# Will this change to a Trainium2 kernel pass its check?

The kernel runs 3 model parts in a row (starcoder3, gmlpb, pe) on the 8 cores of one Trainium2 chip. It is written with Tile and Bass and kept as a source tree under src/, which a build step joins into one file. The check builds it, runs it in the instruction-level simulator with the race detector on, and compares the outputs with a reference. The source before the change passes.

## The change

~~~diff
--- a/src/gmlp/enter.py
+++ b/src/gmlp/enter.py
@@ -41,7 +41,7 @@
         for j in range(3):
             c = 1536 * side + 512 * j
             i, ps = s.m["seeded"][j] if side else _seed(s, b, c, ring)
-            pe.wait(s.m["ghT"], s.m["win", b])
+            pe.wait(s.m["ghT"], s.m["win", b, side])
             for k in range(4):
                 for h in (0, 1):
                     last = pe.e.matmul(ps[64 * h : 64 * h + 64, :256], lhsT=s.ghT[:, k], rhs=s.win[b][:, k, c + 256 * h : c + 256 * h + 256], start=False, stop=k == 3)
--- a/src/gmlp/order.py
+++ b/src/gmlp/order.py
@@ -1,43 +1,43 @@
 from src.gmlp import enter, gate, plan, pos
 from src.pe import plan as eplan
 from src.star import down
-from src.star.order import fill, settle
+from src.star.order import fill
 def run(s):
     ring, big, s.down_ring = s.banks.ring(1, 2), s.banks.ring(3, 4, 0), s.banks.ring(5, 6, 7)
     x, ready = s.y0[:64, :512], list(s.m["y0", 0])
     for b in (0, 1):
         enter.norm_in(s, b, x, ready)
-        fill(s, 2)
-        if b == 0:
-            down.own(s, 0, range(4, 5), s.down_ring, s.act)
+        fill(s, 11)
         enter.turn(s, b, ring)
         enter.seed(s, b, big)
+        fill(s, 2)
         enter.project(s, b, big)
         if b == 0:
-            win0_over = (s.pe, s.pe.n)
-            plan.load_win1(s, (2,), s.m["sv"])
+            plan.load_win1(s, 1, (0, 1), [s.m["sv"], (s.pe, s.pe.n)])
+            down.own(s, 0, range(4, 5), s.down_ring, s.act)
         else:
-            eplan.load(s, ("w_o",), s.m["sv"])
-        pos.turn(s, b, ring, s.act)
-        fill(s, 4 if b else 5)
+            down.settle(s)
+            down.send(s, 1, after=s.m["sv"])
+        fill(s, 8)
+        pos.turn(s, b, ring)
+        fill(s, 8)
         gate.mix(s, b, big)
         if b == 0:
-            plan.load_win1(s, (3,), s.m["gate"])
+            plan.load_win1(s, 1, (2, 3), [s.m["gate"]])
+            plan.load_win1(s, 0, range(4), ())
             plan.load_rest1(s)
+            down.send_rows(s, 0, [s.m["gate"]])
+        else:
+            down.send(s, 2, after=s.m["gate"])
         gate.seed(s, b, big, x, ready)
-        fill(s, 3)
+        fill(s, 15)
         out = (s.gX, s.y1)[b]
         ready = gate.leave(s, b, s.banks.ring(1, 2, 3), out)
-        if b == 0:
-            settle(s)
-            down.send_rows(s, 0)
-            s.sp.wait(win0_over, (s.pe, s.pe.n))
-            eplan.load(s, ("w_k", "w_q"), None)
         x = out
-    eplan.load(s, ("w_v",), s.m["gate"])
+    eplan.load(s, ("w_up",), [s.m["gate"]])
     gate.send(s, ready)
-    settle(s)
-    eplan.load(s, ("w_up", "w_down"), s.m["all1", 0])
+    down.settle(s)
+    eplan.load(s, ("w_down",), [s.m["all1", 0]])
     eplan.load_scale(s, s.els, "ls_a", None)
     eplan.load_scale(s, s.elm, "ls_m", None)
     s.m["block1_over"] = [(s.pe, s.pe.n), (s.dve, s.dve.n), (s.act, s.act.n)]
--- a/src/gmlp/plan.py
+++ b/src/gmlp/plan.py
@@ -2,9 +2,8 @@
 from src.common.plan import region
 from src.gmlp.config import N
 def place(s):
-    f, c, a = region(s, "F"), region(s, "C", 6144), region(s, "A")
-    s.win = [f.take("win0", [128, 4, 3072]), a.take("win1", [128, 4, 3072])]
-    s.wout = [c.take("wout0", [128, 12, 512]), a.take("wout1", [128, 12, 512])]
+    s.win = [region(s, "F").take(f"win{b}", [128, 4, 3072]) for b in (0, 1)]
+    s.wout = [region(s, "C", 6144).take("wout0", [128, 12, 512]), region(s, "E", 15360).take("wout1", [128, 12, 512])]
     d = region(s, "D")
     s.wpos_raw = d.take("wpos_raw", [128, 4, 512])
     old = region(s, "G", s.xown_byte)
@@ -22,7 +21,7 @@
     s.bin_rows, s.bout_rows = [s.rows_a, s.rows_c], [s.rows_a[96:97, :512], s.rows_a[96:97, 512:]]
 def load_first(s, after):
     st, ins = s.stream, s.ins
-    s.m["win", 0] = st.slices(s.win[0], rows(ins[N + "w_in0"]), 1, after)
+    s.m["win", 0, 0] = s.m["win", 0, 1] = st.slices(s.win[0], rows(ins[N + "w_in0"]), 1, after)
     s.m["wout", 0] = st.slices(s.wout[0], rows(ins[N + "w_out0"]), 6)
 def _rows(s, out, b):
     return [s.stream.load(out[32 * i : 32 * i + 1, :], b[i * 1024 : (i + 1) * 1024].unsqueeze(0)) for i in range(3)]
@@ -36,14 +35,13 @@
     s.m["gsbs"] = []
     for b in (0, 1):
         s.m["gsbs"] += [st.load(s.gs[b], ins[N + f"g_s{b}"].partition_broadcast(128)), st.load(s.bs[b], ins[N + f"b_s{b}"].partition_broadcast(128))]
-    load_win1(s, (0, 1), None)
-def load_win1(s, ks, after):
-    s.sp.wait(after)
-    w = rows(s.ins[N + "w_in1"])
+    s.m["wout", 1] = st.slices(s.wout[1], rows(ins[N + "w_out1"]), 6)
+def load_win1(s, side, ks, after):
+    s.sp.wait(*after)
+    w, c = rows(s.ins[N + "w_in1"]), slice(1536 * side, 1536 * side + 1536)
     for k in ks:
-        s.m.setdefault(("win", 1), []).append(s.stream.load(s.win[1][:, k : k + 1], w[:, k : k + 1]))
+        s.m.setdefault(("win", 1, side), []).append(s.stream.load(s.win[1][:, k : k + 1, c], w[:, k : k + 1, c]))
 def load_rest1(s):
     s.m["bin", 1] = _rows(s, s.rows_c, s.ins[N + "b_in1"])
     s.m["wpos", 1] = s.stream.load(s.wpos_raw, rows(s.ins[N + "w_pos1"]), s.m["pos_turned", 0])
-    s.m["wout", 1] = s.stream.slices(s.wout[1], rows(s.ins[N + "w_out1"]), 6)
 
--- a/src/gmlp/pos.py
+++ b/src/gmlp/pos.py
@@ -1,8 +1,9 @@
 from src.common.banks import half
-def turn(s, b, ring, clock):
+def turn(s, b, ring):
     pe, reads = s.pe, []
     s.m["posT", b] = []
     for p in range(4):
+        clock = (s.act, s.dve)[p % 2]
         i, ps = ring.take(pe)
         pe.wait(s.m["wpos", b], s.m["ident"])
         for r in range(4):
--- a/src/pe/mlp.py
+++ b/src/pe/mlp.py
@@ -32,7 +32,7 @@
                 last = pe.e.matmul(ps, lhsT=s.ehid[:, k, t * 128 : (t + 1) * 128], rhs=s.ew["w_down"][:, k, j * 512 : (j + 1) * 512], start=k == 0, stop=k == 3)
             done = pe.mark(last)
             clock = s.dve if t % 2 else s.act
-            clock.wait(done, *s.m["down_over"])
+            clock.wait(done, *s.m["block1_over"])
             out = s.epart[:, t, j * 512 : (j + 1) * 512]
             mark = clock.mark(clock.e.copy(out, ps) if clock is s.act else clock.e.tensor_copy(out, ps))
             ring.give(b, mark)
@@ -42,7 +42,7 @@
     dve = s.dve
     bias = (s.c["ones"][96:97, :48], s.rows_c[96:97, :], s.m["ebd"])
     b, ps, mark = fold_halves(s, s.egot, range(TILES), 512, [s.m["egot", 0], s.m["egot", 1]], ring, bias)
-    dve.wait(mark, s.m["els_m"], s.m["ex2s"], *s.m["down_over"])
+    dve.wait(mark, s.m["els_m"], s.m["ex2s"])
     for j in range(2):
         js = slice(512 * j, 512 * j + 512)
         m = dve.mark(dve.e.tensor_tensor(s.y2[:, js], ps[64 * j : 64 * j + 48, :], s.elm[:, js], ALU.mult))
--- a/src/pe/order.py
+++ b/src/pe/order.py
@@ -2,30 +2,34 @@
 from src.common.kit import ACT
 from src.pe import attend, enter, mlp, out, plan, qkv
 from src.star import down
-from src.star.order import fill, settle
+from src.star.order import fill
 def run(s):
     B = s.banks.ring
+    own = lambda j, ring=s.down_ring, clock=s.act: down.own(s, j, range(5), ring, clock)
     consts.build_late(s)
     s.preload(ACT.Exp)
     qkv.tables(s, B(1, 2))
-    fill(s, 4)
+    fill(s, 31)
+    own(1)
     enter.own_columns(s, s.pid["pool"])
     plan.store_y1(s)
+    down.send(s, 3, after=s.m["all1", 0])
     enter.normalise(s, [B(i) for i in (1, 2, 3, 4)])
-    settle(s)
-    for j in (1, 2, 3, 4):
-        down.send(s, j, after=s.m["all1", 0])
+    down.send(s, 4)
+    fill(s, 5)
     big, small = B(1, 2), B(3, 4)
-    sr, tr, mr = B(6, 7), B(3, 4), B(5)
+    sr, tr, mr = B(0, 7), B(3, 4), B(1)
     k, q = qkv.block(s, "w_k", big), qkv.block(s, "w_q", big)
     qkv.evacuate(s, "w_k", k, big, small)
     v = qkv.block(s, "w_v", big)
     qkv.evacuate(s, "w_q", q, big, small)
     qkv.evacuate(s, "w_v", v, big, small)
+    s.down_ring = B(5, 6, 2)
     for u in range(9):
         if u < 6:
             attend.scores(s, u, sr)
             attend.start(s, u, sr)
+            fill(s, 3)
         if 1 <= u < 7:
             attend.finish(s, u - 1)
         if u == 1:
@@ -37,26 +41,24 @@
     attend.send(s)
     s.preload(ACT.Gelu_apprx_tanh)
     fill(s, 99)
-    s.m["down_over"] = [(s.pe, s.pe.n)]
+    down.settle(s)
     own_ring, out_ring = B(0, 5), B(1, 2)
-    own = lambda j: down.own(s, j, range(5), own_ring, s.act)
-    own(1)
+    own(2, own_ring)
+    down.send_rows(s, 1, [s.m["emixall"]])
+    down.send(s, 5)
+    own(3, own_ring)
     out.weight_sums(s, B(4))
     for t in range(3):
         out.tile(s, t, out_ring)
     out.send_stats(s)
     out.send_x2(s, B(3))
-    own(2)
-    down.send_rows(s, 1)
-    own(3)
+    own(4, own_ring)
     out.statistics(s, [B(6), B(7)])
-    down.send(s, 5, after=s.m["eh2"])
+    down.send_rows(s, 2, [s.m["eh2"]])
     mlp.up(s, B(1, 2, 3, 4))
     out.send_residual(s)
-    own(4)
-    down.send_rows(s, 2)
+    own(5, own_ring)
+    down.send_rows(s, 3)
     mlp.down(s, B(4, 5, 6, 7))
-    own(5)
-    down.send_rows(s, 3)
     mlp.own(s, B(1, 2))
 
--- a/src/pe/plan.py
+++ b/src/pe/plan.py
@@ -1,26 +1,33 @@
 from src.common import softmax
 from src.common.clock import Ring
-from src.common.kit import F32, rows
+from src.common.kit import BF, F32, rows
 from src.common.plan import region
 from src.pe.config import N, T, D, TILES
 def place(s):
-    f, a, c, b = region(s, "F"), region(s, "A"), region(s, "C", 6144), region(s, "B")
-    s.ew = {n: f.take("e" + n, [128, k, m]) for n, k, m in (("w_k", 8, 128), ("w_q", 8, 128), ("w_v", 8, 128), ("w_o", 8, 128), ("w_up", 8, 512), ("w_down", 4, D))}
+    f, a, c, d = region(s, "F"), region(s, "A"), region(s, "C", 6144), region(s, "D")
+    s.ew = {n: a.take("e" + n, [128, k, m]) for n, k, m in (("w_k", 8, 128), ("w_q", 8, 128), ("w_v", 8, 128), ("w_o", 8, 128), ("w_up", 8, 512), ("w_down", 4, D))}
     s.all1 = c.take("all1", [128, 4, 512])
     s.emixall = c.take("emixall", [128, 8, T])
     s.els = c.take("els", [128, 128])
-    s.ehT, s.eh2, s.ex2s = a.take("ehT", [128, 8, T]), a.take("eh2", [128, 8, T]), a.take("ex2s", [48, 8, 128])
-    s.eq, s.ek, s.evT = (a.take(n, [128, T]) for n in ("eq", "ek", "evT"))
-    s.ev = a.take("ev", [128, TILES, 128])
-    s.exn = Ring([a.take(f"exn{i}", [128, 512]) for i in range(3)])
-    s.epT = Ring([a.take(f"epT{i}", [128, TILES, T]) for i in range(2)])
-    s.e_soft = softmax.rings(a, "esm", T)
-    s.emix, s.ehown = a.take("emix", [128, T]), a.take("ehown", [128, T])
-    s.ex2, s.exown = a.take("ex2", [128, TILES, 128]), a.take("exown", [128, TILES, 128])
-    s.ehid = a.take("ehid", [128, 4, T])
-    s.ehn = Ring([a.take(f"ehn{i}", [128, 128]) for i in range(2)])
+    under = lambda x, name, shape, dtype=F32: region(s, "F", x).take(name, shape, dtype)
+    at = a.at_ - a.first
+    s.etmp = Ring([region(s, "A", at + 3072 * i).take(f"etmp{i}", [128, 2, T], F32) for i in range(2)])
+    s.ehT, s.eh2 = a.take("ehT", [128, 8, T]), a.take("eh2", [128, 8, T])
+    s.erows = under(f.at_ - f.first, "erows", [2, 2, T], BF)
+    s.eq, s.ek, s.evT = (f.take(n, [128, T]) for n in ("eq", "ek", "evT"))
+    s.ev = f.take("ev", [128, TILES, 128])
+    s.espread = under(f.at_ - f.first, "espread", [128, 2, T])
+    s.exn = Ring([f.take(f"exn{i}", [128, 512]) for i in range(3)])
+    s.epT = Ring([f.take(f"epT{i}", [128, TILES, T]) for i in range(2)])
+    s.e_soft = softmax.rings(f, "esm", T)
+    s.ewide = [None, under(f.at_ - f.first, "ewide1", [128, TILES, 128], BF)]
+    s.ehown, s.emix = f.take("ehown", [128, T]), f.take("emix", [128, T])
+    s.ex2, s.exown = f.take("ex2", [128, TILES, 128]), f.take("exown", [128, TILES, 128])
+    s.ehid, s.ex2s = f.take("ehid", [128, 4, T]), f.take("ex2s", [48, 8, 128])
+    s.ehn = Ring([f.take(f"ehn{i}", [128, 128]) for i in range(2)])
+    assert f.at_ - f.first <= 24 * 1024
     s.ejunk = region(s, "F", 24 * 1024 + 1792).take("ejunk", [128, 128])
-    s.epart, s.egot, s.y2 = b.take("epart", [128, TILES, D]), b.take("egot", [128, TILES, D]), b.take("y2", [48, D])
+    s.epart, s.egot, s.y2 = d.take("epart", [128, TILES, D]), d.take("egot", [128, TILES, D]), d.take("y2", [48, D])
     s.elm = region(s, "E", 28672).take("elm", [48, D])
     s.ebo = region(s, "F", 24 * 1024 + 1536).take("ebo", [1, 128])
     s.all2 = [s.nc.dram_tensor(f"all2_{h}", [T, 512], s.y2.dtype) for h in range(2)]
@@ -30,13 +37,11 @@
     s.eraw = [g.take(f"eraw{i}", [128, TILES, 32]) for i in range(2)]
     q = region(s, "G", s.xown_byte, s.xown_byte + 4096)
     r = region(s, "G", s.xown_byte + 8192, s.q_byte)
-    s.ewide = [r.take("ewide0", [128, TILES, 128]), region(s, "A", 30592).take("ewide1", [128, TILES, 128])]
+    s.ewide[0] = r.take("ewide0", [128, TILES, 128])
     s.e_rope = [Ring([x.take(f"erope_{n}{i}", [128, T]) for i in range(2)]) for n, x in zip("sab", (q, q, r))]
     s.est, s.egot_st, s.etot = q.take("est", [128, TILES, 2], F32), q.take("egot_st", [128, 8, TILES, 2], F32), q.take("etot", [128, TILES, 2], F32)
-    s.etmp = Ring([region(s, "A", 3072 * i).take(f"etmp{i}", [128, 2, T], F32) for i in range(2)])
-    s.espread = region(s, "A", 17408).take("espread", [128, 2, T], F32)
     s.egb, s.egw, s.evals = q.take("egb", [128, 8, 2]), q.take("egw", [128, 4, 2], F32), q.take("evals", [128, TILES, 2], F32)
-    s.ehilo, s.erows = q.take("ehilo", [128, TILES, 2, 2]), region(s, "A", 14336).take("erows", [2, 2, T])
+    s.ehilo = q.take("ehilo", [128, TILES, 2, 2])
     s.esmall, s.eln = q.take("esmall", [128, 3, TILES], F32), q.take("eln", [128, TILES, 8], F32)
 def load_early(s, after):
     st, ins = s.stream, s.ins
@@ -44,7 +49,7 @@
     s.m["ebo"] = st.load(s.ebo, ins[N + "b_o"].unsqueeze(0))
     s.m["ebd"] = st.load(s.rows_c[96:97, :], ins[N + "b_down"].unsqueeze(0))
 def load(s, names, after):
-    s.sp.wait(after)
+    s.sp.wait(*after)
     for n in names:
         s.m["e", n] = s.stream.slices(s.ew[n], rows(s.ins[N + n]), 8)
 def load_scale(s, out, name, after):
--- a/src/star/down.py
+++ b/src/star/down.py
@@ -2,22 +2,22 @@
 from src.common.kit import ALU, rows
 from src.common.plan import region
 from src.star.config import N, CHUNKS, TILES, D
-GROUPS = ((0, 1), (1, 2), (3, 3))
+SLOTS = 3
 ROWS = ((0, 1), (1, 2), (3, 2), (5, 1))
 def place(s):
-    s.wd = region(s, "B").take("wd", [128, 6, D])
-    e = region(s, "E")
-    one = e.take("part1", [128, TILES, 1024])
+    b = region(s, "B")
+    s.wd = [b.take(f"wd{j}", [128, 6, 512]) for j in range(6)]
     s.bd80 = region(s, "E").take("bd80", [80, D])
-    s.part = [region(s, "E", 10240).take("part0", [128, TILES, 512]), one, e.take("part2", [128, TILES, 1536])]
+    s.part = [region(s, "E", 5120 * (j % SLOTS)).take(f"part{j}", [128, TILES, 512]) for j in range(6)]
     s.got = [region(s, "G", s.xown_byte).take("got0", [128, TILES, 512])]
-    d = region(s, "D")
-    s.got += [d.take(f"got{j}", [128, TILES, 512]) for j in range(1, 6)]
+    s.got += [region(s, "B", 6144 * (j - 1)).take(f"got{j}", [128, TILES, 512]) for j in range(1, 5)]
+    s.got += [region(s, "D", 14336).take("got5", [128, TILES, 512])]
     s.y0 = region(s, "C").take("y0", [80, D])
     s.all0 = [s.nc.dram_tensor(f"all0_{r}", [640, 512 * n], s.y0.dtype) for r, (_, n) in enumerate(ROWS)]
 def load(s, after):
     s.m["bd80"] = s.stream.load(s.bd80, s.ins[N + "b_down"].partition_broadcast(80), after)
-    s.m["wd"] = s.stream.slices(s.wd, rows(s.ins[N + "w_down"]), 1)
+    w = rows(s.ins[N + "w_down"])
+    s.m["wd"] = [s.stream.load(s.wd[j], w[:, :, 512 * j : 512 * j + 512]) for j in range(6)]
 def send_residual(s):
     s.m["x2s"] = s.exchange.scatter("x2", s.x2s, s.x2, "R (S p) i f -> S (i p) R f", [s.m["x2", t] for t in range(TILES)])
     s.m["residual_sent"] = s.exchange.read
@@ -27,33 +27,35 @@
     s.m["x2b"] = s.dve.mark(s.dve.e.tensor_tensor(x, x, s.bd80, ALU.add))
 def partial(s, j, t, ring, clock):
     pe = s.pe
-    g = next(i for i, (f, n) in enumerate(GROUPS) if f <= j < f + n)
-    at = 512 * (j - GROUPS[g][0])
     c = next(i for i, (f, n) in enumerate(CHUNKS) if f <= t < f + n)
     b, ps = ring.take(pe)
-    pe.wait(s.m["hid", c])
+    pe.wait(s.m["hid", c], s.m["wd"][j])
     for k in range(6):
-        pe.wait(s.m["wd"][k])
-        last = pe.e.matmul(ps, lhsT=s.hid[:, k, t * 128 : (t + 1) * 128], rhs=s.wd[:, k, j * 512 : (j + 1) * 512], start=k == 0, stop=k == 5)
+        if k:
+            yield
+        last = pe.e.matmul(ps, lhsT=s.hid[:, k, t * 128 : (t + 1) * 128], rhs=s.wd[j][:, k], start=k == 0, stop=k == 5)
     done = pe.mark(last)
     def empty():
-        over = (s.m["mixall_read"], s.m.get("x2b"), s.m["part_sent", 0] if g == 2 else None)
+        over = (s.m["mixall_read"], s.m.get("x2b"), s.m["part_sent", j - SLOTS] if j >= SLOTS else None)
         clock.wait(done, *over)
-        out = s.part[g][:, t, at : at + 512]
+        out = s.part[j][:, t]
         mark = clock.mark(clock.e.copy(out, ps) if clock is s.act else clock.e.tensor_copy(out, ps))
         ring.give(b, mark)
-        s.m.setdefault(("partial", g), {})[j, t] = mark
-    return empty
+        s.m["partial", j, t] = mark
+    s.unsettled = empty
+    yield
+def settle(s):
+    empty, s.unsettled = s.unsettled, None
+    if empty:
+        empty()
 def send(s, j, t0=0, n=TILES, after=None):
-    g, first = next((i, f) for i, (f, w) in enumerate(GROUPS) if f <= j < f + w)
-    at = slice(512 * (j - first), 512 * (j - first) + 512)
-    marks = [m for (jj, t), m in s.m["partial", g].items() if jj == j and t0 <= t < t0 + n]
+    marks = [s.m["partial", j, t] for t in range(t0, t0 + n)]
     if (j, t0) == (0, 0):
         marks.append(s.exchange.signal("free", [s.m["residual_sent"], *s.m["h_read"]]))
     tiles = slice(t0, t0 + n)
-    mark = s.exchange.scatter(f"dn{j}_{t0}", s.got[j][:, tiles], s.part[g][:, tiles, at], "R (S p) i f -> S (R p) i f", [*marks, after])
+    mark = s.exchange.scatter(f"dn{j}_{t0}", s.got[j][:, tiles], s.part[j][:, tiles], "R (S p) i f -> S (R p) i f", [*marks, after])
     s.m.setdefault(("got", j), []).append(mark)
-    s.m.setdefault(("part_sent", g), []).append(s.exchange.read)
+    s.m.setdefault(("part_sent", j), []).append(s.exchange.read)
 def own(s, j, tiles, ring, clock):
     js, first, rows = slice(j * 512, (j + 1) * 512), 16 * tiles[0], 16 * (tiles[-1] + 1)
     res = s.x2s.rearrange("p R f -> p (R f)")[:rows, js]
@@ -64,9 +66,9 @@
     ring.give(b, done)
     s.m["folded", j] = mark
     s.m["y0", j] = [*s.m.get(("y0", j), []), done]
-def send_rows(s, r):
+def send_rows(s, r, after=()):
     f, w = ROWS[r]
     out = s.all0[r][:, :].rearrange("(i s p) f -> s i p f", s=8, p=16)
-    ready = [m for j in range(f, f + w) for m in s.m["y0", j]]
+    ready = [*(m for j in range(f, f + w) for m in s.m["y0", j]), *after]
     s.m["all0", r] = s.exchange.to_root(f"y0_{r}", lambda rank: [(out[rank], s.y0[:, f * 512 : (f + w) * 512])], ready)
 
--- a/src/star/order.py
+++ b/src/star/order.py
@@ -16,7 +16,7 @@
     fold.build(s)
     qkv.pad_weights(s)
     s.m["half"] = s.pool.mark(s.pool.e.memset(s.half, -0.5))
-    s.turn_ring = B(5, 6, 7)
+    s.turn_ring, s.unsettled = B(5, 6, 7), None
     first.stats(s, 0)
     first.sum_on_act(s, 2)
     first.normalise(s, 0)
@@ -137,27 +137,28 @@
         up.block(s, 1, m, ring)
         if m == 4:
             for t in range(2):
-                down.partial(s, 0, t, s.down_ring, (s.dve, s.act)[t % 2])()
+                _partial(s, t)
             down.send(s, 0, 0, 2)
     up_over = [(s.pe, s.pe.n), (s.act, s.act.n)]
     for t in (2, 3):
-        down.partial(s, 0, t, s.down_ring, (s.dve, s.act)[t % 2])()
+        _partial(s, t)
     down.send(s, 0, 2, 2)
     gplan.load_second(s, up_over, s.m["got", 0])
     eplan.load_early(s, up_over)
-    s.bulk = iter([(0, 4)] + [(j, t) for j in range(1, 6) for t in range(5)])
-    fill(s, 1)
-    settle(s)
-    down.send(s, 0, 4, 1)
-    fill(s, 2)
+    eplan.load(s, ("w_k", "w_q", "w_v", "w_o"), ())
+    s.bulk = _bulk(s)
+    fill(s, 11)
     down.own(s, 0, range(4), s.down_ring, s.act)
+def _partial(s, t):
+    for _ in down.partial(s, 0, t, s.down_ring, (s.dve, s.act)[t % 2]):
+        pass
+    down.settle(s)
+def _bulk(s):
+    for j, t in [(0, 4)] + [(j, t) for j in range(1, 6) for t in range(5)]:
+        down.settle(s)
+        yield from down.partial(s, j, t, s.down_ring, s.act)
 def fill(s, n):
+    down.settle(s)
     for _ in range(n):
-        j, t = next(s.bulk, (None, None))
-        settle(s)
-        if j is None:
-            return
-        s.m["unsettled"] = down.partial(s, j, t, s.down_ring, s.act)
-def settle(s):
-    s.m.pop("unsettled", lambda: None)()
+        next(s.bulk, None)
 
~~~

## Review

The diff drops down.send(s, 0, 4, 1) from src/star/order.py and moves own of column group 0, tile 4, behind load_win1. The question is which calls of send and own and the marks "got" and "part_sent" exist in src/ outside the hunks, and whether another line sends tile 4 of group 0.

~~~text
$ grep -rnE 'down\.send|down\.own|fold_tiles|"got"|part_sent|unsettled|down_over|s\.got\b|"partial"|block1_over|down_ring|mixall_read|emixall' src
src/pe/mlp.py:35:            clock.wait(done, *s.m["down_over"])
src/pe/mlp.py:45:    dve.wait(mark, s.m["els_m"], s.m["ex2s"], *s.m["down_over"])
src/pe/order.py:17:        down.send(s, j, after=s.m["all1", 0])
src/pe/order.py:40:    s.m["down_over"] = [(s.pe, s.pe.n)]
src/pe/order.py:42:    own = lambda j: down.own(s, j, range(5), own_ring, s.act)
src/pe/order.py:50:    down.send_rows(s, 1)
src/pe/order.py:53:    down.send(s, 5, after=s.m["eh2"])
src/pe/order.py:57:    down.send_rows(s, 2)
src/pe/order.py:60:    down.send_rows(s, 3)
src/pe/plan.py:10:    s.emixall = c.take("emixall", [128, 8, T])
src/pe/enter.py:8:    s.pool.wait(s.m["all1", 0], s.m["block1_over"])
src/pe/enter.py:12:    dve.wait(s.m["all1", 0], s.m["block1_over"])
src/pe/enter.py:28:    act.wait(s.m["block1_over"])
src/pe/attend.py:36:    s.m["emixall"] = s.exchange.gather("emix", s.emixall, s.emix, "R p t -> S p R t", [s.m["emix", h] for h in (0, 1)])
src/pe/out.py:11:    pe.wait(s.m["emixall"])
src/pe/out.py:13:        last = pe.e.matmul(o, lhsT=s.emixall[:, k, t * 128 : (t + 1) * 128], rhs=s.ew["w_o"][:, k], start=False, stop=k == 7)
src/gmlp/order.py:6:    ring, big, s.down_ring = s.banks.ring(1, 2), s.banks.ring(3, 4, 0), s.banks.ring(5, 6, 7)
src/gmlp/order.py:12:            down.own(s, 0, range(4, 5), s.down_ring, s.act)
src/gmlp/order.py:33:            down.send_rows(s, 0)
src/gmlp/order.py:43:    s.m["block1_over"] = [(s.pe, s.pe.n), (s.dve, s.dve.n), (s.act, s.act.n)]
src/star/down.py:13:    s.got = [region(s, "G", s.xown_byte).take("got0", [128, TILES, 512])]
src/star/down.py:15:    s.got += [d.take(f"got{j}", [128, TILES, 512]) for j in range(1, 6)]
src/star/down.py:40:        over = (s.m["mixall_read"], s.m.get("x2b"), s.m["part_sent", 0] if g == 2 else None)
src/star/down.py:45:        s.m.setdefault(("partial", g), {})[j, t] = mark
src/star/down.py:50:    marks = [m for (jj, t), m in s.m["partial", g].items() if jj == j and t0 <= t < t0 + n]
src/star/down.py:54:    mark = s.exchange.scatter(f"dn{j}_{t0}", s.got[j][:, tiles], s.part[g][:, tiles, at], "R (S p) i f -> S (R p) i f", [*marks, after])
src/star/down.py:55:    s.m.setdefault(("got", j), []).append(mark)
src/star/down.py:56:    s.m.setdefault(("part_sent", g), []).append(s.exchange.read)
src/star/down.py:60:    b, ps, mark = fold(s, s.got[j], tiles, rows, s.m["got", j], ring, res, s.m["x2b"])
src/star/order.py:119:    s.m["mixall_read"] = [(s.pe, s.pe.n)]
src/star/order.py:129:    down.send_residual(s)
src/star/order.py:132:    down.load(s, [s.m["h2", 4], *s.m["mixall_read"], *(s.m["acc", 1, j] for j in range(3)), s.m["vT", 1], s.m["kv_read", 1]])
src/star/order.py:135:    s.down_ring = B(5, 6, 7, 0)
src/star/order.py:140:                down.partial(s, 0, t, s.down_ring, (s.dve, s.act)[t % 2])()
src/star/order.py:141:            down.send(s, 0, 0, 2)
src/star/order.py:144:        down.partial(s, 0, t, s.down_ring, (s.dve, s.act)[t % 2])()
src/star/order.py:145:    down.send(s, 0, 2, 2)
src/star/order.py:146:    gplan.load_second(s, up_over, s.m["got", 0])
src/star/order.py:151:    down.send(s, 0, 4, 1)
src/star/order.py:153:    down.own(s, 0, range(4), s.down_ring, s.act)
(42 lines in all)
~~~

Printed lines show three sends of group 0 before the change: src/star/order.py:141, 145 and 151. The diff drops line 151 and adds no other send of group 0; src/star/down.py:60 hands s.got[0] to fold. Hazards so far: unwritten got0 tile 4, recycled part slots, A, B, D, E and F placements, moved waits. Where is fold defined and used?

~~~text
$ grep -rnE 'import .*fold|def fold|fold_halves|fold\(|def (region|scatter|gather|to_root|slices|load|signal|take|give)\b' src
src/pe/mlp.py:1:from src.common.fold import fold_halves
src/pe/mlp.py:44:    b, ps, mark = fold_halves(s, s.egot, range(TILES), 512, [s.m["egot", 0], s.m["egot", 1]], ring, bias)
src/pe/plan.py:46:def load(s, names, after):
src/common/clock.py:30:    def take(self, clock):
src/common/clock.py:40:    def give(self, i, *marks):
src/common/arena.py:24:    def take(self, name, shape, dtype=BF):
src/common/banks.py:11:    def take(self, clock):
src/common/banks.py:18:    def give(self, i, *marks):
src/common/stream.py:8:    def load(self, out, in_, after=()):
src/common/stream.py:15:    def slices(self, out, in_, step, after=()):
src/common/plan.py:12:def region(s, span, first=0, last=None):
src/common/vectors.py:12:def load(s):
src/common/fold.py:13:def fold(s, got, tiles, rows, arrived, ring, residual, ready):
src/common/fold.py:23:def fold_halves(s, got, tiles, n, arrived, ring, bias):
src/common/exchange.py:22:    def signal(self, name, after=()):
src/common/exchange.py:29:    def gather(self, name, out, in_, pattern, after=(), **sizes):
src/common/exchange.py:31:    def scatter(self, name, out, in_, pattern, after=(), **sizes):
src/common/exchange.py:33:    def to_root(self, name, parts_of, after=()):
src/build.py:158:def load(name):
src/star/down.py:1:from src.common.fold import fold
src/star/down.py:18:def load(s, after):
src/star/down.py:60:    b, ps, mark = fold(s, s.got[j], tiles, rows, s.m["got", j], ring, res, s.m["x2b"])
src/star/order.py:1:from src.common import consts, fold, rope, vectors
src/star/up.py:9:def load(s):
src/star/out.py:14:def load(s):
~~~

The result places fold at src/common/fold.py:13, and down.py imports it from src.common.fold. Following the dropped send, the question is which tiles fold reads when own passes range(4, 5) or range(4), and what marks it waits on.

~~~text
$ cat -n src/common/fold.py | sed -n '1,45p'
1	from src.common.kit import ALU
2	MIDDLE = 64
3	def build(s):
4	    pool, comb = s.pool, s.comb
5	    mark = pool.mark(pool.e.memset(comb, 0.0))
6	    t = comb[:, MIDDLE : MIDDLE + 16]
7	    for r in range(8):
8	        pool.wait(mark)
9	        mark = pool.mark(pool.e.affine_select(out=t, in_=t, compare_op=ALU.not_equal, fill=1.0, base=-16 * r, pattern=[[-1, 16]], channel_multiplier=1))
10	    s.m["comb"] = mark
11	def window(s, i, rows):
12	    return s.comb[:, MIDDLE - 16 * i : MIDDLE - 16 * i + rows]
13	def fold(s, got, tiles, rows, arrived, ring, residual, ready):
14	    pe, n = s.pe, got.shape[2]
15	    b, ps = ring.take(pe)
16	    o = ps[:rows, :n]
17	    pe.wait(ready, s.m["comb"])
18	    pe.e.matmul(o, lhsT=s.c["ident"][:rows, :rows], rhs=residual, start=True, stop=False)
19	    pe.wait(arrived)
20	    for i in tiles:
21	        last = pe.e.matmul(o, lhsT=window(s, i, rows), rhs=got[:, i], start=False, stop=i == tiles[-1])
22	    return b, o, pe.mark(last)
23	def fold_halves(s, got, tiles, n, arrived, ring, bias):
24	    pe, rows = s.pe, 16 * len(tiles)
25	    ones, row, ready = bias
26	    b, ps = ring.take(pe)
27	    pe.wait(ready)
28	    for h in range(2):
29	        pe.e.matmul(ps[64 * h : 64 * h + rows, :n], lhsT=ones[:, :rows], rhs=row[:, h * n : (h + 1) * n], start=True, stop=False)
30	    pe.wait(*arrived)
31	    for i in tiles:
32	        for h in range(2):
33	            o = ps[64 * h : 64 * h + rows, :n]
34	            last = pe.e.matmul(o, lhsT=window(s, i, rows), rhs=got[:, i, h * n : (h + 1) * n], start=False, stop=i == tiles[-1])
35	    return b, ps, pe.mark(last)
~~~

The earlier listings showed the call of fold at src/star/down.py:60. The question is which rows own fills in y0, which tiles it hands over, and what the sends of src/star/down.py:47-56 cover with t0 and n.

~~~text
$ cat -n src/star/down.py | sed -n '1,72p'
1	from src.common.fold import fold
2	from src.common.kit import ALU, rows
3	from src.common.plan import region
4	from src.star.config import N, CHUNKS, TILES, D
5	GROUPS = ((0, 1), (1, 2), (3, 3))
6	ROWS = ((0, 1), (1, 2), (3, 2), (5, 1))
7	def place(s):
8	    s.wd = region(s, "B").take("wd", [128, 6, D])
9	    e = region(s, "E")
10	    one = e.take("part1", [128, TILES, 1024])
11	    s.bd80 = region(s, "E").take("bd80", [80, D])
12	    s.part = [region(s, "E", 10240).take("part0", [128, TILES, 512]), one, e.take("part2", [128, TILES, 1536])]
13	    s.got = [region(s, "G", s.xown_byte).take("got0", [128, TILES, 512])]
14	    d = region(s, "D")
15	    s.got += [d.take(f"got{j}", [128, TILES, 512]) for j in range(1, 6)]
16	    s.y0 = region(s, "C").take("y0", [80, D])
17	    s.all0 = [s.nc.dram_tensor(f"all0_{r}", [640, 512 * n], s.y0.dtype) for r, (_, n) in enumerate(ROWS)]
18	def load(s, after):
19	    s.m["bd80"] = s.stream.load(s.bd80, s.ins[N + "b_down"].partition_broadcast(80), after)
20	    s.m["wd"] = s.stream.slices(s.wd, rows(s.ins[N + "w_down"]), 1)
21	def send_residual(s):
22	    s.m["x2s"] = s.exchange.scatter("x2", s.x2s, s.x2, "R (S p) i f -> S (i p) R f", [s.m["x2", t] for t in range(TILES)])
23	    s.m["residual_sent"] = s.exchange.read
24	def add_bias(s):
25	    x = s.x2s.rearrange("p R f -> p (R f)")
26	    s.dve.wait(s.m["x2s"], s.m["bd80"])
27	    s.m["x2b"] = s.dve.mark(s.dve.e.tensor_tensor(x, x, s.bd80, ALU.add))
28	def partial(s, j, t, ring, clock):
29	    pe = s.pe
30	    g = next(i for i, (f, n) in enumerate(GROUPS) if f <= j < f + n)
31	    at = 512 * (j - GROUPS[g][0])
32	    c = next(i for i, (f, n) in enumerate(CHUNKS) if f <= t < f + n)
33	    b, ps = ring.take(pe)
34	    pe.wait(s.m["hid", c])
35	    for k in range(6):
36	        pe.wait(s.m["wd"][k])
37	        last = pe.e.matmul(ps, lhsT=s.hid[:, k, t * 128 : (t + 1) * 128], rhs=s.wd[:, k, j * 512 : (j + 1) * 512], start=k == 0, stop=k == 5)
38	    done = pe.mark(last)
39	    def empty():
40	        over = (s.m["mixall_read"], s.m.get("x2b"), s.m["part_sent", 0] if g == 2 else None)
41	        clock.wait(done, *over)
42	        out = s.part[g][:, t, at : at + 512]
43	        mark = clock.mark(clock.e.copy(out, ps) if clock is s.act else clock.e.tensor_copy(out, ps))
44	        ring.give(b, mark)
45	        s.m.setdefault(("partial", g), {})[j, t] = mark
46	    return empty
47	def send(s, j, t0=0, n=TILES, after=None):
48	    g, first = next((i, f) for i, (f, w) in enumerate(GROUPS) if f <= j < f + w)
49	    at = slice(512 * (j - first), 512 * (j - first) + 512)
50	    marks = [m for (jj, t), m in s.m["partial", g].items() if jj == j and t0 <= t < t0 + n]
51	    if (j, t0) == (0, 0):
52	        marks.append(s.exchange.signal("free", [s.m["residual_sent"], *s.m["h_read"]]))
53	    tiles = slice(t0, t0 + n)
54	    mark = s.exchange.scatter(f"dn{j}_{t0}", s.got[j][:, tiles], s.part[g][:, tiles, at], "R (S p) i f -> S (R p) i f", [*marks, after])
55	    s.m.setdefault(("got", j), []).append(mark)
56	    s.m.setdefault(("part_sent", g), []).append(s.exchange.read)
57	def own(s, j, tiles, ring, clock):
58	    js, first, rows = slice(j * 512, (j + 1) * 512), 16 * tiles[0], 16 * (tiles[-1] + 1)
59	    res = s.x2s.rearrange("p R f -> p (R f)")[:rows, js]
60	    b, ps, mark = fold(s, s.got[j], tiles, rows, s.m["got", j], ring, res, s.m["x2b"])
61	    clock.wait(mark)
62	    out, src = s.y0[first:rows, js], ps[first:]
63	    done = clock.mark(clock.e.copy(out, src) if clock is s.act else clock.e.tensor_copy(out, src))
64	    ring.give(b, done)
65	    s.m["folded", j] = mark
66	    s.m["y0", j] = [*s.m.get(("y0", j), []), done]
67	def send_rows(s, r):
68	    f, w = ROWS[r]
69	    out = s.all0[r][:, :].rearrange("(i s p) f -> s i p f", s=8, p=16)
70	    ready = [m for j in range(f, f + w) for m in s.m["y0", j]]
71	    s.m["all0", r] = s.exchange.to_root(f"y0_{r}", lambda rank: [(out[rank], s.y0[:, f * 512 : (f + w) * 512])], ready)
~~~

Line src/common/fold.py:21 reads got[:, i] for each passed tile, and own passes tile 4, whose send at src/star/order.py:151 the diff drops. To settle stale bytes and the moved placements, which other tiles lie in regions A to G, and where do they begin?

~~~text
$ grep -rnE 'region\(|xown_byte|q_byte|[acdefgbxr]\.take\(|Arena|SPANS' src
src/pe/mlp.py:7:        b, ps = ring.take(pe)
src/pe/mlp.py:29:            b, ps = ring.take(pe)
src/pe/plan.py:7:    f, a, c, b = region(s, "F"), region(s, "A"), region(s, "C", 6144), region(s, "B")
src/pe/plan.py:8:    s.ew = {n: f.take("e" + n, [128, k, m]) for n, k, m in (("w_k", 8, 128), ("w_q", 8, 128), ("w_v", 8, 128), ("w_o", 8, 128), ("w_up", 8, 512), ("w_down", 4, D))}
src/pe/plan.py:9:    s.all1 = c.take("all1", [128, 4, 512])
src/pe/plan.py:10:    s.emixall = c.take("emixall", [128, 8, T])
src/pe/plan.py:11:    s.els = c.take("els", [128, 128])
src/pe/plan.py:12:    s.ehT, s.eh2, s.ex2s = a.take("ehT", [128, 8, T]), a.take("eh2", [128, 8, T]), a.take("ex2s", [48, 8, 128])
src/pe/plan.py:13:    s.eq, s.ek, s.evT = (a.take(n, [128, T]) for n in ("eq", "ek", "evT"))
src/pe/plan.py:14:    s.ev = a.take("ev", [128, TILES, 128])
src/pe/plan.py:15:    s.exn = Ring([a.take(f"exn{i}", [128, 512]) for i in range(3)])
src/pe/plan.py:16:    s.epT = Ring([a.take(f"epT{i}", [128, TILES, T]) for i in range(2)])
src/pe/plan.py:18:    s.emix, s.ehown = a.take("emix", [128, T]), a.take("ehown", [128, T])
src/pe/plan.py:19:    s.ex2, s.exown = a.take("ex2", [128, TILES, 128]), a.take("exown", [128, TILES, 128])
src/pe/plan.py:20:    s.ehid = a.take("ehid", [128, 4, T])
src/pe/plan.py:21:    s.ehn = Ring([a.take(f"ehn{i}", [128, 128]) for i in range(2)])
src/pe/plan.py:22:    s.ejunk = region(s, "F", 24 * 1024 + 1792).take("ejunk", [128, 128])
src/pe/plan.py:23:    s.epart, s.egot, s.y2 = b.take("epart", [128, TILES, D]), b.take("egot", [128, TILES, D]), b.take("y2", [48, D])
src/pe/plan.py:24:    s.elm = region(s, "E", 28672).take("elm", [48, D])
src/pe/plan.py:25:    s.ebo = region(s, "F", 24 * 1024 + 1536).take("ebo", [1, 128])
src/pe/plan.py:28:    g = region(s, "G", 2304, 4864)
src/pe/plan.py:29:    s.ecos, s.esin = g.take("ecos", [128, T]), g.take("esin", [128, T])
src/pe/plan.py:30:    s.eraw = [g.take(f"eraw{i}", [128, TILES, 32]) for i in range(2)]
src/pe/plan.py:31:    q = region(s, "G", s.xown_byte, s.xown_byte + 4096)
src/pe/plan.py:32:    r = region(s, "G", s.xown_byte + 8192, s.q_byte)
src/pe/plan.py:33:    s.ewide = [r.take("ewide0", [128, TILES, 128]), region(s, "A", 30592).take("ewide1", [128, TILES, 128])]
src/pe/plan.py:34:    s.e_rope = [Ring([x.take(f"erope_{n}{i}", [128, T]) for i in range(2)]) for n, x in zip("sab", (q, q, r))]
src/pe/plan.py:36:    s.etmp = Ring([region(s, "A", 3072 * i).take(f"etmp{i}", [128, 2, T], F32) for i in range(2)])
src/pe/plan.py:37:    s.espread = region(s, "A", 17408).take("espread", [128, 2, T], F32)
src/pe/plan.py:39:    s.ehilo, s.erows = q.take("ehilo", [128, TILES, 2, 2]), region(s, "A", 14336).take("erows", [2, 2, T])
src/pe/enter.py:19:    banks = [r.take(pe) for r in rings]
src/pe/attend.py:6:    b, ps = ring.take(pe)
src/pe/attend.py:26:    b, ps = ring.take(pe)
src/pe/qkv.py:10:    i, ps = ring.take(pe)
src/pe/qkv.py:33:    i, ps = ring.take(s.pe)
src/pe/out.py:7:    b, ps = ring.take(pe)
src/pe/out.py:30:    b, ps = ring.take(pe)
src/pe/out.py:44:    b, ps = ring.take(pe)
src/schedule.py:29:    g = s.g = region(s, "G")
src/schedule.py:32:    s.cos, s.sin = g.take("cos", [128, 640]), g.take("sin", [128, 640])
(129 lines in all)
~~~

Listing lines place region at src/common/plan.py:12, which place functions in the diff call for every moved tile. The question is how large each span is and whether region releases or guards earlier tiles when it places one on another.

~~~text
$ cat -n src/common/plan.py | sed -n '1,50p'
1	from src.common.arena import Region
2	from src.common.kit import KB
3	SPANS = {
4	    "G": (0, 30),
5	    "A": (30, 66),
6	    "B": (66, 102),
7	    "C": (102, 120),
8	    "D": (120, 150),
9	    "E": (150, 180),
10	    "F": (180, 206),
11	}
12	def region(s, span, first=0, last=None):
13	    a, b = SPANS[span]
14	    return Region(s.arena, a * KB + first, a * KB + last if last else b * KB)
~~~

The diff rewrites src/star/order.py from line 137 on, and the dropped send stood at line 151. The question is what up_over covers before the early load of w_k, w_q, w_v and w_o.

~~~text
$ cat -n src/star/order.py | sed -n '100,165p'
100	        if 1 <= u < 16:
101	            attend.finish(s, u - 1)
102	        if 2 <= u < 17:
103	            attend.turn(s, u - 2, s.flip_ring)
104	        yield
105	def back(s):
106	    B = s.banks.ring
107	    wo = B(0, 1)
108	    for _ in range(5):
109	        next(s.attention)
110	    for t in range(5):
111	        for third, _ in enumerate(out.tile(s, t, wo)):
112	            next(s.attention, None)
113	            if t in (2, 3) and third == 0:
114	                norm2.turn(s, t - 2, s.flip_ring)
115	        norm2.send_stats(s, t)
116	        if t:
117	            norm2.normalise(s, t - 1)
118	    s.preload(ACT.Gelu_apprx_tanh)
119	    s.m["mixall_read"] = [(s.pe, s.pe.n)]
120	    attention_over = [(s.pe, s.pe.n), (s.dve, s.dve.n), (s.act, s.act.n), (s.pool, s.pool.n), *s.m["mix_read"]]
121	    ring = B(2, 3, 4)
122	    up.block(s, 0, 0, ring)
123	    norm2.turn(s, 2, s.flip_ring)
124	    norm2.normalise(s, 4)
125	    up.block(s, 0, 1, ring)
126	    norm2.turn(s, 3, s.flip_ring)
127	    up.block(s, 0, 2, ring)
128	    norm2.turn(s, 4, s.flip_ring)
129	    down.send_residual(s)
130	    for m in range(3, 6):
131	        up.block(s, 0, m, ring)
132	    down.load(s, [s.m["h2", 4], *s.m["mixall_read"], *(s.m["acc", 1, j] for j in range(3)), s.m["vT", 1], s.m["kv_read", 1]])
133	    gplan.load_first(s, attention_over)
134	    down.add_bias(s)
135	    s.down_ring = B(5, 6, 7, 0)
136	    for m in range(6):
137	        up.block(s, 1, m, ring)
138	        if m == 4:
139	            for t in range(2):
140	                down.partial(s, 0, t, s.down_ring, (s.dve, s.act)[t % 2])()
141	            down.send(s, 0, 0, 2)
142	    up_over = [(s.pe, s.pe.n), (s.act, s.act.n)]
143	    for t in (2, 3):
144	        down.partial(s, 0, t, s.down_ring, (s.dve, s.act)[t % 2])()
145	    down.send(s, 0, 2, 2)
146	    gplan.load_second(s, up_over, s.m["got", 0])
147	    eplan.load_early(s, up_over)
148	    s.bulk = iter([(0, 4)] + [(j, t) for j in range(1, 6) for t in range(5)])
149	    fill(s, 1)
150	    settle(s)
151	    down.send(s, 0, 4, 1)
152	    fill(s, 2)
153	    down.own(s, 0, range(4), s.down_ring, s.act)
154	def fill(s, n):
155	    for _ in range(n):
156	        j, t = next(s.bulk, (None, None))
157	        settle(s)
158	        if j is None:
159	            return
160	        s.m["unsettled"] = down.partial(s, j, t, s.down_ring, s.act)
161	def settle(s):
162	    s.m.pop("unsettled", lambda: None)()
~~~

The listing was cut at 40 of 129 lines and did not show the tiles of regions A to G under src/star; src/common/plan.py:4-10 gave the spans, and src/star/order.py:142-152 showed up_over and the dropped send. Which src/star and src/schedule.py tiles lie at xown_byte, in A, B, E and F?

~~~text
$ grep -rnE 'region\(s, "|xown_byte =|q_byte =|"xown"|s\.hid =|s\.wup|s\.xown\b =' src
src/pe/plan.py:7:    f, a, c, b = region(s, "F"), region(s, "A"), region(s, "C", 6144), region(s, "B")
src/pe/plan.py:22:    s.ejunk = region(s, "F", 24 * 1024 + 1792).take("ejunk", [128, 128])
src/pe/plan.py:24:    s.elm = region(s, "E", 28672).take("elm", [48, D])
src/pe/plan.py:25:    s.ebo = region(s, "F", 24 * 1024 + 1536).take("ebo", [1, 128])
src/pe/plan.py:28:    g = region(s, "G", 2304, 4864)
src/pe/plan.py:31:    q = region(s, "G", s.xown_byte, s.xown_byte + 4096)
src/pe/plan.py:32:    r = region(s, "G", s.xown_byte + 8192, s.q_byte)
src/pe/plan.py:33:    s.ewide = [r.take("ewide0", [128, TILES, 128]), region(s, "A", 30592).take("ewide1", [128, TILES, 128])]
src/pe/plan.py:36:    s.etmp = Ring([region(s, "A", 3072 * i).take(f"etmp{i}", [128, 2, T], F32) for i in range(2)])
src/pe/plan.py:37:    s.espread = region(s, "A", 17408).take("espread", [128, 2, T], F32)
src/pe/plan.py:39:    s.ehilo, s.erows = q.take("ehilo", [128, TILES, 2, 2]), region(s, "A", 14336).take("erows", [2, 2, T])
src/schedule.py:29:    g = s.g = region(s, "G")
src/schedule.py:37:    early = s.early = region(s, "B", 28 * 1024)
src/schedule.py:43:    s.q_byte = g.at_ - g.first
src/gmlp/plan.py:5:    f, c, a = region(s, "F"), region(s, "C", 6144), region(s, "A")
src/gmlp/plan.py:8:    d = region(s, "D")
src/gmlp/plan.py:10:    old = region(s, "G", s.xown_byte)
src/gmlp/plan.py:19:    s.rows_a, s.rows_c = d.take("rows_a", [128, 1024]), region(s, "D", 28672).take("rows_c", [128, 1024])
src/gmlp/plan.py:20:    s.y1 = region(s, "D", 27648).take("y1", [64, 512])
src/star/down.py:8:    s.wd = region(s, "B").take("wd", [128, 6, D])
src/star/down.py:9:    e = region(s, "E")
src/star/down.py:11:    s.bd80 = region(s, "E").take("bd80", [80, D])
src/star/down.py:12:    s.part = [region(s, "E", 10240).take("part0", [128, TILES, 512]), one, e.take("part2", [128, TILES, 1536])]
src/star/down.py:13:    s.got = [region(s, "G", s.xown_byte).take("got0", [128, TILES, 512])]
src/star/down.py:14:    d = region(s, "D")
src/star/down.py:16:    s.y0 = region(s, "C").take("y0", [80, D])
src/star/first.py:7:    f, b, d = region(s, "F"), region(s, "B"), region(s, "D")
src/star/first.py:12:    s.ln_junk = region(s, "D", 18432).take("ln_junk", [128, D])
src/star/norm2.py:9:    t = region(s, "G", 2304, 2304 + 2560)
src/star/norm2.py:15:    s.h2 = region(s, "D").take("h2", [128, TILES, 8, 3, 128])
src/star/up.py:6:    s.wu = region(s, "A").take("wu", [128, 24, 768])
src/star/up.py:7:    q = region(s, "G", s.q_byte)
src/star/up.py:8:    s.hid = q.take("hid", [128, 6, T])
src/star/attend.py:7:    f = region(s, "F")
src/star/attend.py:11:    e = region(s, "E")
src/star/qkv.py:15:    s.x2s = region(s, "G", at).take("x2s", [80, 8, 384])
src/star/qkv.py:16:    c = region(s, "B", 18432)
src/star/out.py:6:    c, g = region(s, "C"), s.g
src/star/out.py:8:    s.xown_byte = g.at_ - g.first
src/star/out.py:9:    s.xown = g.take("xown", [128, TILES, 384])
(43 lines in all)
~~~

The result gave src/star/out.py:8-9 for xown_byte and xown, src/gmlp/plan.py:10 for old at that same place, and src/star/up.py:6-8 for wu in A and hid in G. What lies around got0, which src/star/down.py:13 starts at xown_byte?

~~~text
$ cat -n src/star/out.py | sed -n '1,30p'
1	from concourse import bass
2	from src.common.kit import ALU, ACT, rows
3	from src.common.plan import region
4	from src.star.config import N, TILES
5	def place(s):
6	    c, g = region(s, "C"), s.g
7	    s.wo = c.take("wo", [128, 24, 384])
8	    s.xown_byte = g.at_ - g.first
9	    s.xown = g.take("xown", [128, TILES, 384])
10	    s.x2 = g.take("x2", [128, TILES, 384])
11	    tail = region(s, "F", 24 * 1024)
12	    s.bo = tail.take("bo", [1, 384])
13	    s.junk = tail.take("junk", [128, 384])
14	def load(s):
15	    pid = s.pid["sp"] = s.nc.sync.partition_id()
16	    st, x = s.stream, s.ins[N + "x"].rearrange("(t p) n -> p t n", p=128)
17	    s.m["xown"] = st.load(s.xown, x[:, :, bass.ds(pid * 384, 384)])
18	    s.m["bo"] = st.load(s.bo, s.ins[N + "b_o"].unsqueeze(0))
19	    s.m["wo"] = st.slices(s.wo, rows(s.ins[N + "w_o"]), 12)
20	def tile(s, t, ring):
21	    pe, dve, act = s.pe, s.dve, s.act
22	    b, ps = ring.take(pe)
23	    pe.wait(s.m["bo"], s.m["ones"])
24	    pe.e.matmul(ps[:, :384], lhsT=s.c["ones"][:1, :], rhs=s.bo, start=True, stop=False)
25	    pe.wait(s.m["mixall", t])
26	    for k in range(24):
27	        pe.wait(s.m["wo"][k])
28	        last = pe.e.matmul(ps[:, :384], lhsT=s.mixall[t][:, k // 3, k % 3], rhs=s.wo[:, k], start=False, stop=k == 23)
29	        if k % 8 == 7 and k < 23:
30	            yield
~~~

src/star/out.py:8-10 places xown (5 x 384 x 2 = 3840 bytes) and then x2 at xown_byte, so got0 tile 4, bytes 4096 to 5119, lies on x2 bytes. What does the simulator or build do with a read of bytes last written through another tensor or never written?

~~~text
$ grep -rnE '[Uu]ninit|unwritten|never written|not written|another tensor|stale|[Rr]ead before|bad read|poison' lib/concourse
(library or docs, not printed)
~~~

The search was cut at 40 of 104 lines, but lib/concourse/timeline_sim.py:176 holds a switch for uninitialized reads that is on by default. Does the tracking of that check follow bytes only, or the tensor that owns them, so that x2 bytes read as got0 are reported?

~~~text
$ grep -rnE 'uninitialized_read|uninit_|initialized by|owner.*(byte|tensor)|overlap.*(tensor|alloc)|different (tensor|allocation)|(tensor|alloc).*(clobber|overwritten|reused|replaced)' lib/concourse
(library or docs, not printed)
~~~

The output did not show whether the check follows bytes or owners. The diff's placement take calls run through Region.take at src/common/arena.py:24. Are got0 and x2 separate tensors at one address, or views of one tensor? That weighs between bad read and wrong values.

~~~text
$ cat -n src/common/arena.py | sed -n '1,50p'
1	from src.common.kit import BF, F32, KB
2	SBUF_BYTES = 206 * KB
3	WIDTH = {BF: 2, F32: 4}
4	class Arena:
5	    def __init__(self, nc, stack):
6	        self.nc, self.placed, self.names = nc, [], set()
7	        self.start = (nc.sbuf_base + 31) // 32 * 32
8	        self.slab = stack.enter_context(nc.sbuf_tensor("slab", [128, SBUF_BYTES // 2], BF))
9	        assert nc.sbuf_base >= self.start + SBUF_BYTES
10	        self.banks = [stack.enter_context(nc.psum_tensor(f"bank{i}", [128, 512], F32)) for i in range(8)]
11	    def at(self, name, byte, shape, dtype=BF):
12	        n = WIDTH[dtype]
13	        for s in shape[1:]:
14	            n *= s
15	        assert byte % 32 == 0 and byte + n <= SBUF_BYTES, (name, byte, n)
16	        assert name not in self.names, name
17	        self.names.add(name)
18	        t = self.nc.alloc_sbuf_tensor_at(name, list(shape), dtype, offset=self.start + byte)
19	        self.placed.append(t)
20	        return t[tuple(slice(None) for _ in shape)]
21	class Region:
22	    def __init__(self, arena, first, last):
23	        self.arena, self.first, self.last, self.at_ = arena, first, last, first
24	    def take(self, name, shape, dtype=BF):
25	        n = WIDTH[dtype]
26	        for s in shape[1:]:
27	            n *= s
28	        t = self.arena.at(name, self.at_, shape, dtype)
29	        self.at_ += (n + 31) // 32 * 32
30	        assert self.at_ <= self.last, (name, self.at_, self.last)
31	        return t
32	    def reset(self):
33	        self.at_ = self.first
~~~

src/common/arena.py:18 allocates each named tile separately at a fixed byte, so got0 and x2 are distinct tensors over shared bytes. Still open: cross-core reuse of B by got1 to got4, the gmlp tiles at xown_byte, the new F, A and D tenants, and how the simulator tracks owners. The remaining question for the check is whether the unsent tile 4 of got0 is reported as a bad read.

## Verdict

1. The change re-times the down projection, moves tiles among A, B, D, E and F, and drops down.send(s, 0, 4, 1), src/star/order.py:151.
2. Before, group 0 had three sends: lines 141 (tiles 0, 1), 145 (tiles 2, 3) and 151 (tile 4). Each appends its arrival mark to "got", 0 at src/star/down.py:55. A grep over src/ shows no other send of group 0, and the diff adds none.
3. The diff keeps down.own(s, 0, range(4, 5)) in src/gmlp/order.py. It passes got0 and the marks to fold (src/star/down.py:60). fold waits on those marks, now two, and multiplies got[:, 4] (src/common/fold.py:19-21). The wait is met; the tile was never delivered.
4. got0 starts at xown_byte (down.py:13). Tile 4 covers bytes 4096 to 5119; xown takes 5 x 384 x 2 = 3840, then x2 follows (src/star/out.py:8-10). Arena.at makes them separate tensors (src/common/arena.py:18), so the matmul reads another tensor's bytes. A byte-only check would likely give wrong values instead.
5. Part slots: part j >= 3 waits for part_sent j - 3 in the diff; for slot 0 the unsent tile has no reader.
6. w_k to w_o enter A over wu (src/star/up.py:6) behind up_over, passed to load_early just before; whether the stream waits in order was not read. Open: cross-core reuse of B by got1 to got4, win1 over win0, F and D tenants. The missing send weighs most.

Forecast: bad read.

## The check

~~~text
tile_stack_starcoder3_gmlpb_pe.py: 39 modules, 1804 lines
E   concourse.bass_interp.WorkerFailure: Worker process crashed during simulation: 1 (exit code 1), 2 (exit code 1), 3 (exit code 1), 4 (exit code 1), 5 (exit code 1), 6 (exit code 1), 7 (exit code 1), 8 (exit code 1)
E   Worker 1 raised RuntimeError: Attempt to read data for sbuf tensor timed_kernel/got0_207 (id: 116) accessed memory that's potentially conflicting with
E     - timed_kernel/x2_130 (debug: Some(OpDebugInfo(OpDebugInfoData { op_name: None, tensorizer_id: None, filename: Some("tile_stack_starcoder3_gmlpb_pe.py"), lineno: Some(51), bass_funcname: Some("common_arena__Arena.at"), kernel_name: Some("test_tile_stack_starcoder3_gmlpb_pe:timed_kernel"), 
E    [len(self.mem_ids) = 214]
E   caused by RuntimeError: in instruction I-16800: OpDebugInfo(OpDebugInfoData { op_name: None, tensorizer_id: None, filename: Some("tile_stack_starcoder3_gmlpb_pe.py"), lineno: Some(324), bass_funcname: Some("common_fold__fold"), kernel_name: Some("test_tile_stack_starcoder3_gmlpb_pe:timed_kernel"), 
E   (The other workers' errors are in this exception's `raised`, and on stderr.)
1 failed
~~~

## Finding the cause

The message names got0 read over bytes last written through x2 by fold, which fits tile 4 of got0 being unsent. Before a send is put back: which tiles does gmlp place at xown_byte, and which loads of load_second wait for the got0 marks?

~~~text
$ cat -n src/gmlp/plan.py | sed -n '1,50p'
1	from src.common.kit import F32, rows
2	from src.common.plan import region
3	from src.gmlp.config import N
4	def place(s):
5	    s.win = [region(s, "F").take(f"win{b}", [128, 4, 3072]) for b in (0, 1)]
6	    s.wout = [region(s, "C", 6144).take("wout0", [128, 12, 512]), region(s, "E", 15360).take("wout1", [128, 12, 512])]
7	    d = region(s, "D")
8	    s.wpos_raw = d.take("wpos_raw", [128, 4, 512])
9	    old = region(s, "G", s.xown_byte)
10	    s.posT = [old.take(f"posT{b}", [128, 4, 512]) for b in (0, 1)]
11	    s.gX = d.take("gX", [64, 512])
12	    s.gxn, s.ghT = d.take("gxn", [64, 512]), d.take("ghT", [128, 4, 64])
13	    s.uv = d.take("uv", [128, 1536])
14	    s.sv, s.mixed = d.take("sv", [128, 4, 192]), d.take("mixed", [128, 4, 192])
15	    s.gate, s.gpT = d.take("gate", [64, 8, 192]), d.take("gpT", [128, 12, 64])
16	    s.gs = [d.take(f"gs{b}", [128, 192]) for b in (0, 1)]
17	    s.bs = [d.take(f"bs{b}", [128, 192]) for b in (0, 1)]
18	    s.rows_a, s.rows_c = d.take("rows_a", [128, 1024]), region(s, "D", 28672).take("rows_c", [128, 1024])
19	    s.y1 = region(s, "D", 27648).take("y1", [64, 512])
20	    s.gsm = d.take("gsm", [128, 48], F32)
21	    s.bin_rows, s.bout_rows = [s.rows_a, s.rows_c], [s.rows_a[96:97, :512], s.rows_a[96:97, 512:]]
22	def load_first(s, after):
23	    st, ins = s.stream, s.ins
24	    s.m["win", 0, 0] = s.m["win", 0, 1] = st.slices(s.win[0], rows(ins[N + "w_in0"]), 1, after)
25	    s.m["wout", 0] = st.slices(s.wout[0], rows(ins[N + "w_out0"]), 6)
26	def _rows(s, out, b):
27	    return [s.stream.load(out[32 * i : 32 * i + 1, :], b[i * 1024 : (i + 1) * 1024].unsqueeze(0)) for i in range(3)]
28	def load_second(s, up_over, quiet):
29	    st, ins = s.stream, s.ins
30	    s.sp.wait(*up_over)
31	    s.m["bin", 0] = _rows(s, s.rows_a, ins[N + "b_in0"])
32	    s.sp.wait(*quiet)
33	    s.m["wpos", 0] = st.load(s.wpos_raw, rows(ins[N + "w_pos0"]))
34	    s.m["bout"] = [st.load(s.bout_rows[b], ins[N + f"b_out{b}"].unsqueeze(0)) for b in (0, 1)]
35	    s.m["gsbs"] = []
36	    for b in (0, 1):
37	        s.m["gsbs"] += [st.load(s.gs[b], ins[N + f"g_s{b}"].partition_broadcast(128)), st.load(s.bs[b], ins[N + f"b_s{b}"].partition_broadcast(128))]
38	    s.m["wout", 1] = st.slices(s.wout[1], rows(ins[N + "w_out1"]), 6)
39	def load_win1(s, side, ks, after):
40	    s.sp.wait(*after)
41	    w, c = rows(s.ins[N + "w_in1"]), slice(1536 * side, 1536 * side + 1536)
42	    for k in ks:
43	        s.m.setdefault(("win", 1, side), []).append(s.stream.load(s.win[1][:, k : k + 1, c], w[:, k : k + 1, c]))
44	def load_rest1(s):
45	    s.m["bin", 1] = _rows(s, s.rows_c, s.ins[N + "b_in1"])
46	    s.m["wpos", 1] = s.stream.load(s.wpos_raw, rows(s.ins[N + "w_pos1"]), s.m["pos_turned", 0])
~~~

src/gmlp/plan.py:9-10 puts posT0 over got0 tiles 0 to 3 and posT1 over tile 4; line 32 waits for quiet before wpos, and quiet is the got0 marks at that call. How does the scatter that send uses issue, wait and mark arrivals, and on which engine?

~~~text
$ cat -n src/common/exchange.py | sed -n '1,75p'
1	from concourse.replica_groups import CoreAddress, get_dma_mask_from_physical, logical_to_physical_core_id
2	from src.common.clock import Count
3	LANES = 6
4	ROOT_TOTAL = 96
5	class Exchange:
6	    def __init__(self, tc, pool):
7	        self.tc, self.pool, self.n = tc, pool, 0
8	        self.lanes = [Count(tc, f"sent{i}") for i in range(LANES)]
9	        self.last = [None] * LANES
10	    def _lane(self):
11	        i = self.n % LANES
12	        self.n += 1
13	        self.pool.wait(self.last[i])
14	        return i, self.lanes[i]
15	    def _send(self, name, out, in_, after, sizes, **form):
16	        arrived = Count(self.tc, "x_" + name)
17	        i, lane = self._lane()
18	        self.pool.wait(*after)
19	        self.pool.e.remote_dma_broadcast_einops(out, in_, arrived.sem, lane.sem, sizes=sizes or None, **form)
20	        self.last[i] = self.read = lane.expect(self.pool.e.remote_dma_broadcast_local_sem_inc)
21	        return arrived.expect(16)
22	    def signal(self, name, after=()):
23	        arrived = Count(self.tc, "x_" + name)
24	        i, lane = self._lane()
25	        self.pool.wait(*after)
26	        ins = self.pool.e.remote_sem_update_broadcast(arrived.sem, lane.sem).ins
27	        self.last[i] = lane.expect(ins.local_sem_inc())
28	        return arrived.expect(ins.remote_sem_inc())
29	    def gather(self, name, out, in_, pattern, after=(), **sizes):
30	        return self._send(name, out, in_, after, sizes, repeat=pattern)
31	    def scatter(self, name, out, in_, pattern, after=(), **sizes):
32	        return self._send(name, out, in_, after, sizes, rearrange=pattern)
33	    def to_root(self, name, parts_of, after=()):
34	        n = len(parts_of(0))
35	        return self._direct(name, lambda rank: [(0, out, in_) for out, in_ in parts_of(rank)], 16 * n, ROOT_TOTAL * n, after, True)
36	    def to_group(self, name, parts_of, after=()):
37	        near = lambda rank: [(4 * (rank // 4) + r, out, in_) for out, in_ in parts_of(rank) for r in range(4)]
38	        n = 16 * len(near(0))
39	        return self._direct(name, near, n, n, after, False)
40	    def _direct(self, name, sends_of, most, total, after, to_root):
41	        arrived = Count(self.tc, "x_" + name)
42	        i, lane = self._lane()
43	        local, arrivals = {}, [0] * 8
44	        for arm in self.pool.e.switch_core_id():
45	            for count, n in after:
46	                self.pool.e.wait_ge(count.sem, n)
47	            rank, base = arm.logical % 8, arm.logical - arm.logical % 8
48	            engines = 0
49	            for to, out, in_ in sends_of(rank):
50	                phys = logical_to_physical_core_id(base + to, arm.node_id_4)
51	                peer, mask = CoreAddress.from_physical(phys), get_dma_mask_from_physical(arm.pa.phys, phys)
52	                self.pool.e.remote_dma(out, in_, arrived.sem, lane.sem, peer.pnc, peer.rid, mask)
53	                engines += mask.bit_count()
54	                if rank not in local:
55	                    arrivals[to] += mask.bit_count()
56	            local[rank] = engines
57	            if engines < most:
58	                self.pool.e.nop().then_inc(lane.sem, most - engines)
59	            if to_root and rank:
60	                self.pool.e.nop().then_inc(arrived.sem, total)
61	        assert all(a == total or not a for a in arrivals), arrivals
62	        self.last[i] = self.read = lane.expect(most)
63	        return arrived.expect(total)
~~~

src/common/exchange.py:15-21 shows that _send issues on pool, in order, after its marks, and returns the arrival mark. The diff now interleaves partials with own and swaps down_ring mid-partial. How do ring.take and ring.give keep a PSUM bank's owner when a partial is still open?

~~~text
$ cat -n src/common/banks.py | sed -n '1,40p'
1	from src.common.kit import BF
2	class Banks:
3	    def __init__(self, arena):
4	        self.ap = [b[:, :] for b in arena.banks]
5	        self.credit = [[] for _ in self.ap]
6	    def ring(self, *ids):
7	        return BankRing(self, ids)
8	class BankRing:
9	    def __init__(self, banks, ids):
10	        self.banks, self.ids, self.n = banks, ids, 0
11	    def take(self, clock):
12	        i = self.ids[self.n % len(self.ids)]
13	        self.n += 1
14	        marks, self.banks.credit[i] = self.banks.credit[i], None
15	        assert marks is not None, "the bank's last reader comes later in the program"
16	        clock.wait(*marks)
17	        return i, self.banks.ap[i]
18	    def give(self, i, *marks):
19	        self.banks.credit[i] = [*(self.banks.credit[i] or []), *marks]
20	def half(bank):
21	    return bank.bitcast(BF)
~~~

The patch must put a send of tile 4 back after fill has settled partial (0, 4). Which exact lines does src/star/order.py now hold around fill(s, 11), own and _bulk, and does fill settle tile 4 of group 0 before own?

~~~text
$ cat -n src/star/order.py | sed -n '129,166p'
129	    down.send_residual(s)
130	    for m in range(3, 6):
131	        up.block(s, 0, m, ring)
132	    down.load(s, [s.m["h2", 4], *s.m["mixall_read"], *(s.m["acc", 1, j] for j in range(3)), s.m["vT", 1], s.m["kv_read", 1]])
133	    gplan.load_first(s, attention_over)
134	    down.add_bias(s)
135	    s.down_ring = B(5, 6, 7, 0)
136	    for m in range(6):
137	        up.block(s, 1, m, ring)
138	        if m == 4:
139	            for t in range(2):
140	                _partial(s, t)
141	            down.send(s, 0, 0, 2)
142	    up_over = [(s.pe, s.pe.n), (s.act, s.act.n)]
143	    for t in (2, 3):
144	        _partial(s, t)
145	    down.send(s, 0, 2, 2)
146	    gplan.load_second(s, up_over, s.m["got", 0])
147	    eplan.load_early(s, up_over)
148	    eplan.load(s, ("w_k", "w_q", "w_v", "w_o"), ())
149	    s.bulk = _bulk(s)
150	    fill(s, 11)
151	    down.own(s, 0, range(4), s.down_ring, s.act)
152	def _partial(s, t):
153	    for _ in down.partial(s, 0, t, s.down_ring, (s.dve, s.act)[t % 2]):
154	        pass
155	    down.settle(s)
156	def _bulk(s):
157	    for j, t in [(0, 4)] + [(j, t) for j in range(1, 6) for t in range(5)]:
158	        down.settle(s)
159	        yield from down.partial(s, j, t, s.down_ring, s.act)
160	def fill(s, n):
161	    down.settle(s)
162	    for _ in range(n):
163	        next(s.bulk, None)
~~~

src/star/order.py:150-151 show that fill(s, 11) settles partial (0, 4) at its seventh step, since a partial yields six times in the diff, and no send follows. src/common/banks.py:14 lets an open partial keep its bank. With the send of tile 4 restored before own, does the changed kernel pass?

The message names instruction I-16800 in fold reading got0 while the bytes were last written through x2. src/star/order.py:141 and 145 send tiles 0 to 3 of group 0. The line down.send(s, 0, 4, 1), which stood after fill(s, 1) and settle(s), was dropped when the bulk was re-timed, so the scatter dn0_4 is missing. down.own(s, 0, range(4, 5)) in src/gmlp/order.py still calls fold on got[:, 4]; the marks in "got", 0 are those of the first two sends, so the wait at src/common/fold.py:19 is met. Tile 4 covers bytes 4096 to 5119 from xown_byte, and x2 lies from 3840 on (src/star/out.py:8-10). The matmul at src/common/fold.py:21 therefore reads x2 bytes.

~~~diff
--- a/src/star/order.py
+++ b/src/star/order.py
@@ -148,6 +148,7 @@
     eplan.load(s, ("w_k", "w_q", "w_v", "w_o"), ())
     s.bulk = _bulk(s)
     fill(s, 11)
+    down.send(s, 0, 4, 1)
     down.own(s, 0, range(4), s.down_ring, s.act)
 def _partial(s, t):
     for _ in down.partial(s, 0, t, s.down_ring, (s.dve, s.act)[t % 2]):
~~~

Step seven of fill settles partial (0, 4), so its mark exists for the send. The scatter writes tile 4 of got0 on every core, both own calls wait for its arrival, and the check likely passes with the interleaved matmuls and the moved tiles unchanged.

~~~text
tile_stack_starcoder3_gmlpb_pe.py: 39 modules, 1805 lines
Relative error of output 0 in the simulator: 5.228e-03
Relative error of output 1 in the simulator: 7.930e-03
Relative error of output 2 in the simulator: 8.590e-03
1 passed
~~~

## Why

The change dropped down.send(s, 0, 4, 1) from src/star/order.py, leaving group 0 with sends for tiles 0 to 3, while down.own(s, 0, range(4, 5)) in src/gmlp/order.py still had fold read got0 tile 4. The wait on the "got", 0 marks could not cover the missing scatter, because each mark is appended by a send that was made. Tile 4 starts 4096 bytes past xown_byte, inside x2, which begins at 3840. The check reported a read of got0 in fold potentially conflicting with x2; its message does not name the tile index. Adding that one line after fill(s, 11) made the check pass, which isolates the missing send.

For got0, folding all five tiles held where sends covered every tile, and failed where tile 4 had none although the marks for the other tiles were waited on.

Read before the verdict: src/common/fold.py:1-45, src/star/down.py:1-72, src/common/plan.py:1-50, src/star/order.py:100-165, src/star/out.py:1-30, src/common/arena.py:1-50.
